# Will this change to a Trainium2 kernel pass its check?

The kernel runs 3 model parts in a row (whispe, codegen350, persimmon) on the 8 cores of one Trainium2 chip. It is written with Tile and Bass and kept as a source tree under src/, which a build step joins into one file. The check builds it, runs it in the instruction-level simulator with the race detector on, and compares the outputs with a reference. The source before the change passes.

## The change

~~~diff
--- a/src/schedule.py
+++ b/src/schedule.py
@@ -97,14 +97,13 @@
     drain(merge, fold)
     c_setup.place(env, c)
     up, p_fold = w_mlp.up(env, w, 2), p_setup.fold(env, p, const)
-    play(up)
+    play((p_fold, 4), (up, 2))
     w_mlp.finish(env, w, 1, 6)
     norm = {b: c_norm.norm_in(env, c, pool, w.y0, b, (4, 7)[b]) for b in (1, 0)}
-    play((p_fold, 2), norm[1], p_fold)
+    play(norm[1], up, norm[1], up)
+    drain(norm[1])
     w_mlp.finish(env, w, 0, 5)
-    play(norm[1], p_fold, norm[0])
-    drain(norm[1])
-    play(norm[0], p_fold)
+    play(norm[0], (p_fold, 2), norm[0], (p_fold, 2))
     drain(norm[0], p_fold, up, w_mlp.down(env, w, 2, part(env, 0)))
 def codegen(env, const, pool, w, c, p):
     project = c_qkv.Project(env, c, pool)
~~~

## Review

The change reorders p_fold, up, norm and two w_mlp.finish steps in src/schedule.py near line 97. This look asks what play, drain and part do and what surrounds the changed lines.

~~~text
$ cat -n src/schedule.py | sed -n '1,80p'
1	from src.codegen350 import attention as c_attention
2	from src.codegen350 import mlp as c_mlp
3	from src.codegen350 import norm_in as c_norm
4	from src.codegen350 import qkv as c_qkv
5	from src.codegen350 import setup as c_setup
6	from src.common.env import ACT, BF16, P, RANKS
7	from src.common.exchange import Exchange
8	from src.common.order import chain, drain, play, weave
9	from src.common.stream import Stream
10	from src.common.vectors import BiasRows
11	from src.persimmon import finish as p_finish
12	from src.persimmon import mlp as p_mlp
13	from src.persimmon import norm_in as p_norm
14	from src.persimmon import setup as p_setup
15	from src.whispe import attention as w_attention
16	from src.whispe import merge as w_merge
17	from src.whispe import mlp as w_mlp
18	from src.whispe import norm_in as w_norm
19	from src.whispe import qkv as w_qkv
20	from src.whispe import setup as w_setup
21	def run(env, stack, const, pool):
22	    env.stream, env.bias = Stream(env), BiasRows(env, const, 1024)
23	    w, c, p = w_setup.load(env, const), c_setup.load_small(env, const), p_setup.load_small(env, const)
24	    c_setup.load(env, c)
25	    env.exchange = Exchange(env, stack, 28)
26	    w_setup.place(env, w)
27	    with env.tc.manual_schedule():
28	        env.consts.warm(env, 26)
29	        att = whispe_front(env, const, pool, w)
30	        w_setup.place_hidden(env, w)
31	        whispe_attention(env, const, pool, w, c, p, att)
32	        whispe_mlp(env, const, pool, w, c, p)
33	        codegen(env, const, pool, w, c, p)
34	        persimmon(env, w, c, p)
35	def part(env, n):
36	    return env.arena.place(f"part{n % 2}", [P, RANKS, 256], BF16)
37	def whispe_front(env, const, pool, w):
38	    norm, project, warm = w_norm.NormIn(env, w, pool), w_qkv.Project(env, w), env.consts.warm
39	    w_setup.turn_gains(env, w, const)
40	    norm.moments(0)
41	    norm.normalize(0)
42	    norm.moments(1)
43	    norm.normalize(1)
44	    for tt in (2, 3, 4):
45	        norm.moments(tt)
46	    norm.turn(0, 2)
47	    warm(env, 2)
48	    norm.affine(0)
49	    w_setup.turn(env, w, const)
50	    norm.normalize(2)
51	    norm.normalize(3)
52	    norm.moments(5)
53	    project.turned("k", 0)
54	    project.turned("q", 0)
55	    project.values(0)
56	    norm.turn(1, 2)
57	    norm.affine(1)
58	    norm.normalize(4)
59	    norm.normalize(5)
60	    project.turned("k", 1)
61	    project.turned("q", 1)
62	    project.values(1)
63	    norm.turn(2, 2)
64	    warm(env, 3)
65	    norm.affine(2)
66	    project.turned("k", 2)
67	    att = w_attention.attention(env, w, pool, (2, 3, 0, 1, 4, 5))
68	    play(att)
69	    project.values(2)
70	    project.turned("q", 2)
71	    return att
72	def whispe_attention(env, const, pool, w, c, p, att):
73	    fold = w_setup.fold(env, w, const)
74	    play((att, 2), fold)
75	    for _ in range(8):
76	        play(att, fold)
77	    c_setup.widen(env, c)
78	    merge = w_merge.merge(env, w, pool, 0)
79	    play(merge, (att, 2))
80	    env.consts.warm(env, 8, 5)
~~~

Line 27 shows a manual schedule. Line 8 of src/schedule.py names src/common/order.py as the source of chain, drain, play and weave. This look asks how play treats a pair such as (p_fold, 4) and an exhausted generator.

~~~text
$ cat -n src/common/order.py | sed -n '1,60p'
1	def play(*line):
2	    for item in line:
3	        stage, n = item if isinstance(item, tuple) else (item, 1)
4	        for _ in range(n):
5	            if hasattr(stage, "__next__"):
6	                next(stage, None)
7	            else:
8	                stage()
9	def drain(*stages):
10	    for stage in stages:
11	        for _ in stage:
12	            pass
13	def chain(*stages):
14	    for stage in stages:
15	        if hasattr(stage, "__next__"):
16	            yield from stage
17	        else:
18	            made = stage()
19	            if hasattr(made, "__next__"):
20	                yield from made
21	            else:
22	                yield
23	def weave(main, *others, every=1, first=0):
24	    rest = chain(*others)
25	    for n, _ in enumerate(main):
26	        if n >= first and (n - first) % every == every - 1:
27	            next(rest, None)
28	    drain(rest)
~~~

Line 99 of the diff calls w_mlp.up and lines below call w_mlp.finish and w_mlp.down, imported from src/whispe/mlp.py. This look asks what each step of up allocates, reads and writes.

~~~text
$ cat -n src/whispe/mlp.py | sed -n '1,80p'
1	from src.common.arena import Banks
2	from src.common.env import ACT, ALU, BF16, F32, P, RANKS
3	from src.common.hot import Hot, hidden_jobs
4	from src.common.mlp import Partial, hidden, total
5	from src.whispe import config as C
6	def up(env, st, b, banks=(0, 1)):
7	    def gelu(t, ps):
8	        env.nc.scalar.activation(st.hid[b][:, t, :], ps, ACT.Gelu_apprx_tanh, bias=st.b_up[:, t : t + 1])
9	    return hidden(env, Banks(env.arena, banks, "w_up"), st.w_up, lambda kt: env.exchange.inbox.h[b][:, :, kt, :], C.HT, gelu)
10	def up_hot(env, st, b):
11	    def gelu(t, engine, ps):
12	        return engine.activation(st.hid[b][:, t, :], ps, ACT.Gelu_apprx_tanh, bias=st.b_up[:, t : t + 1])
13	    src = env.exchange.inbox.h[b]
14	    jobs = hidden_jobs(st.w_up, lambda kt: src[:, :, kt, :], C.HT, gelu)
15	    Hot(env, f"w_up{b}", (0, 1), (env.nc.scalar,)).run(jobs, [st.w_up, src], [st.hid[b], st.b_up])
16	def down(env, st, b, part, banks=(2, 3, 4, 5)):
17	    terms = [(st.w_down[:, ht, :], st.hid[b][:, ht, :]) for ht in range(C.HT)]
18	    yield from Partial(env, Banks(env.arena, banks, "w_dn"), part, C.KT, ("dve", "act")).add(terms, True, True)
19	    env.exchange.scatter(env.exchange.inbox.parts[b][:], part[:].rearrange("p s f -> p (s f)"))
20	def finish(env, st, b, bank):
21	    own = slice(b * C.BLOCK, (b + 1) * C.BLOCK)
22	    ps = env.arena.bank(bank, [P, C.KT, C.BLOCK], F32, "w_sum")
23	    total(env, ps[:], env.exchange.inbox.parts[b][:].rearrange("p r (k i) -> p r k i", i=C.BLOCK), env.consts.ident)
24	    for ct in range(C.KT):
25	        env.bias.onto_features("w.b_down", ps[:, ct, :], ct, True)
26	    env.nc.vector.tensor_tensor(st.y0[:, :, own], ps[:], st.x1[:, :, own], op=ALU.add)
27	def rows_out(env, st, bank):
28	    nc, y0 = env.nc, env.exchange.inbox.y0
29	    ps = env.arena.bank(bank, [C.OWN, C.DIM], BF16, "w_rows")
30	    for kt in range(C.KT):
31	        nc.tensor.transpose(ps[:, kt * P : (kt + 1) * P], st.y0[:, kt, :], env.consts.ident[:])
32	    rows = env.arena.place("w.rows", [C.OWN, C.DIM], BF16)
33	    nc.scalar.copy(rows[:], ps[:])
34	    by_core = y0[:, :].rearrange("(b r i) n -> r b i n", r=RANKS, i=C.BLOCK)
35	    env.exchange.to_zero(y0[:, :], lambda r: by_core[r], rows[:], lambda: nc.sync.dma_start(env.outs[0][:, :], y0[:, :]))
~~~

The diff builds p_fold from p_setup.fold, imported from src/persimmon/setup.py. This look asks what each step of fold reads and writes and how many steps it has.

~~~text
$ cat -n src/persimmon/setup.py | sed -n '1,80p'
1	from src.common.env import ALU, BF16, F32, P
2	from src.common.fold import add_high, fold_bias, scale_high
3	from src.common.vectors import load_rows, turn_rows
4	from src.persimmon import config as C
5	class State:
6	    pass
7	def load_small(env, const):
8	    st = State()
9	    w = lambda n: env.ins["persimmon_" + n]
10	    sec = env.stream.section("persimmon_small")
11	    st.rows, st.spans = load_rows(const, sec, {k: w(k) for k in ("g_m", "b_m", "b_up")}, "p", None)
12	    env.bias.add_load(sec, "p.b_down", w("b_down"), None)
13	    sec.issue()
14	    return st
15	def load(env, st, name, behind=None):
16	    sec = env.stream.section(f"persimmon_{name}")
17	    setattr(st, name, sec.weight(f"p.{name}", env.ins["persimmon_" + name], 8))
18	    sec.issue(behind=behind)
19	def turn(env, st, const):
20	    st.cols = turn_rows(env, const, env.arena.bank(3, [P, 128], BF16, "cols"), st.rows, st.spans, "p")
21	def fold(env, st, const):
22	    ps = env.arena.bank(1, [P, C.HT], F32, "fold")
23	    yield from fold_bias(env, ps, st.w_up, st.cols.exact("b_m"))
24	    st.b_up = const.tile([P, C.HT], F32, name="p_b_up")
25	    env.nc.vector.tensor_tensor(st.b_up[:], ps[:], st.cols.col("b_up"), op=ALU.add)
26	def scale(env, st):
27	    return scale_high(env, st.w_up, st.cols.col("g_m"))
28	def add(env, st):
29	    return add_high(env, st.w_up, st.cols.col("g_m"))
30	def place(env, st):
31	    a = env.arena
32	    st.hid = a.place("p.hid", [P, C.HT, C.TOKENS], BF16)
33	    st.xn_own = a.place("p.xn_own", [P, C.KH, C.BLOCK], BF16)
34	    st.twice = a.place("p.twice", [P, 2, C.KH, C.BLOCK], BF16)
35	    st.x_flat = a.place("p.x_flat", [P, 2, C.TOKENS], BF16)
36	    st.y2 = a.place("p.y2", [P, C.TT, C.COLS], BF16)
~~~

The diff builds norm from c_norm.norm_in, imported from src/codegen350/norm_in.py. This look asks how many steps norm_in has and which memory each one touches.

~~~text
$ cat -n src/codegen350/norm_in.py | sed -n '1,80p'
1	from src.common.env import F32, P
2	from src.common.norms import norm_columns
3	from src.codegen350 import config as C
4	def norm_in(env, st, pool, y0, b, bank):
5	    x, box = y0[:, :, b * C.BLOCK : (b + 1) * C.BLOCK], env.exchange.inbox
6	    sums = env.arena.bank(bank, [P, 2, C.BLOCK], F32, "c_ln")
7	    send = lambda _: env.exchange.gather(box.h[b][:].rearrange("p r k i -> p r (k i)"), st.h_own[:, b, :, :].rearrange("p k i -> p (k i)"))
8	    yield from norm_columns(env, pool, sums, {0: st.h_own[:, b, :, :]}, x, x, C.EPS, send)
~~~

Fold in src/persimmon/setup.py takes bank 1 at line 22 and reads it at line 25, while w_mlp.up defaults to banks (0, 1). Line 1 of src/whispe/mlp.py imports Banks from src/common/arena.py. This look asks how a bank is allocated and released, and whether it waits for a live earlier tile.

~~~text
$ cat -n src/common/arena.py | sed -n '1,80p'
1	from concourse import mybir
2	BANK, FLOAT32 = 2048, mybir.dt.float32
3	BLOCKS = range(3)
4	def _row(base, *items):
5	    out = {}
6	    for name, size in items:
7	        out[name] = (base, size)
8	        base += size
9	    return out
10	def _end(row):
11	    return max(a + n for a, n in row.values())
12	_W1 = _row(0, ("w.w_k", 2048), ("w.w_q", 2048), ("w.w_v", 2048), ("w.w_o", 16384), ("w.w_up", 8192), ("w.w_down", 8192))
13	_W2 = _row(_end(_W1), ("c.w_kqv", 6144), ("c.w_o", 2048), ("c.w_up", 8192), ("c.w_down", 8192))
14	_W3 = _row(_end(_W2), ("p.w_up", 32768), ("p.w_down", 32768))
15	_HID = _row(0, *[(f"w.hid{b}", 2048) for b in BLOCKS])
16	_P_ACT = _row(_W1["w.w_o"][0], ("p.hid", 4096), ("p.xn_own", 512), ("p.twice", 1024))
17	_IN = _row(_end(_W3), ("in.mix0", 1024), ("in.mix1", 512), *[(f"in.h{b}", 4096) for b in BLOCKS], *[(f"in.parts{b}", 4096) for b in BLOCKS], ("in.cols", 1024))
18	_FRONT = _row(_end(_IN), *[(f"w.x{t}", 2048) for t in range(6)], ("w.q0", 1536), ("w.q1", 1536), ("w.k", 1536), ("w.v", 1536), ("w.h", 12288))
19	_SOFT = _row(_end(_IN), *[(f"w.p{i}", 1536) for i in BLOCKS], *[(f"w.pt{i}", 1536) for i in BLOCKS])
20	_C_ACT = _row(_end(_IN), ("c.h_own", 1024), ("c.q0", 1024), ("c.q1", 1024), ("c.k", 1024), ("c.v", 1024), ("c.mix", 1024), ("c.hid", 4096),
21	              *[(f"c.p{i}", 1024) for i in range(2)], *[(f"c.pt{i}", 1024) for i in range(2)], ("c.y1", 1024))
22	_TABLES = _row(_FRONT["w.h"][0], ("c.wide", 2048))
23	_PART = _row(_FRONT["w.h"][0], ("part0", 4096), ("part1", 4096), ("w.rows", 2048), ("c.rows", 2048))
24	_P_PART = _row(_PART["part0"][0], ("part00", 2048), ("part01", 2048), ("part10", 2048), ("part11", 2048))
25	_BACK = _row(_end(_FRONT), ("w.mix0", 1024), ("w.mix1", 512), ("w.x1", 3072), *[(f"w.h2_own{b}", 512) for b in BLOCKS], ("w.y0", 1536), ("w.own", 2048))
26	_P_BACK = _row(_end(_FRONT), ("p.x_flat", 1024), ("p.y2", 1024), ("p.pos0", 1024), ("p.pos1", 1024))
27	PLAN = {**_W1, **_W2, **_W3, **_HID, **_P_ACT, **_IN, **_FRONT, **_SOFT, **_C_ACT, **_TABLES, **_PART, **_P_PART, **_BACK, **_P_BACK}
28	class Arena:
29	    def __init__(self, env, stack):
30	        self.sbuf = stack.enter_context(env.tc.tile_pool(name="arena", bufs=1))
31	        self.psum = stack.enter_context(env.tc.psum_pool(name="banks", bufs=1))
32	    def place(self, name, shape, dtype):
33	        at, size = PLAN[name]
34	        n = {"bfloat16": 2, "float32": 4}[dtype.name]
35	        for d in shape[1:]:
36	            n *= d
37	        assert n <= size, (name, n, size)
38	        return self.sbuf.tile(list(shape), dtype, name=name.replace(".", "_"), offset=at)
39	    def bank(self, first, shape, dtype, name):
40	        return self.psum.tile(list(shape), dtype, name=name, tag=f"bank{first}_{name}", offset=first * BANK)
41	class Banks:
42	    def __init__(self, arena, firsts, name):
43	        self.arena, self.firsts, self.name, self.n = arena, firsts, name, 0
44	    def next(self):
45	        return self.firsts[self.n % len(self.firsts)]
46	    def take(self, shape, dtype):
47	        first = self.next()
48	        self.n += 1
49	        return self.arena.bank(first, shape, dtype, self.name)
50	class Ring:
51	    def __init__(self, arena, names):
52	        self.arena, self.names, self.n = arena, names, 0
53	    def take(self, shape, dtype):
54	        self.n += 1
55	        return self.arena.place(self.names[(self.n - 1) % len(self.names)], shape, dtype)
~~~

Line 4 of src/whispe/mlp.py imports hidden, total and Partial from src/common/mlp.py. This look asks what each step of hidden issues and which bank it takes in which order.

~~~text
$ cat -n src/common/mlp.py | sed -n '1,80p'
1	from src.common.env import F32, P
2	SPAN, BLOCK = 256, 32
3	def hidden(env, banks, w, src, tiles, evacuate):
4	    nc = env.nc
5	    k_tiles = w.shape[1]
6	    for t in range(tiles):
7	        ps = banks.take([P, SPAN], F32)
8	        for kt in range(k_tiles):
9	            nc.tensor.matmul(ps[:], w[:, kt, t * P : (t + 1) * P], src(kt), start=kt == 0, stop=kt == k_tiles - 1)
10	        evacuate(t, ps[:])
11	        yield
12	class Partial:
13	    def __init__(self, env, banks, part, tiles, engines):
14	        self.env, self.part, self.tiles, self.engines = env, part, tiles, engines
15	        self.banks, self.open = banks, {}
16	    def add(self, terms, first, last):
17	        nc = self.env.nc
18	        for pair in range(self.tiles // 2):
19	            ps = self.open.get(pair) or self.banks.take([P, 2, SPAN], F32)
20	            self.open[pair] = ps
21	            for j in range(2):
22	                out = slice((2 * pair + j) * P, (2 * pair + j + 1) * P)
23	                for n, (w, src) in enumerate(terms):
24	                    start = first and n == 0 and j == 0
25	                    nc.tensor.matmul(ps[:, j, :], w[:, out], src, start=start, stop=last and n == len(terms) - 1, skip_group_check=True)
26	            if last:
27	                self._evacuate(pair, ps)
28	            yield
29	    def _evacuate(self, pair, ps):
30	        nc = self.env.nc
31	        dst = self.part[:, :, 2 * pair * BLOCK : (2 * pair + 2) * BLOCK].rearrange("p s (j i) -> p j s i", j=2)
32	        src = ps[:].rearrange("p j (s i) -> p j s i", i=BLOCK)
33	        if self.engines[pair % len(self.engines)] == "act":
34	            nc.scalar.copy(dst, src)
35	        else:
36	            nc.vector.tensor_copy(dst, src)
37	def total(env, ps, parts, ident, more=(), start=True):
38	    terms = [parts[:, r, :] for r in range(8)] + list(more)
39	    for n, term in enumerate(terms):
40	        env.nc.tensor.matmul(ps, ident[:], term, start=start and n == 0, stop=False, skip_group_check=True)
~~~

Line 2 of src/persimmon/setup.py imports fold_bias from src/common/fold.py. This look asks how many steps it yields and how it accumulates in the fold tile.

~~~text
$ cat -n src/common/fold.py | sed -n '1,60p'
1	from src.common.env import ALU, P
2	def fold_bias(env, ps, w, bias):
3	    k_tiles = w.shape[1]
4	    for t in range(w.shape[2] // P):
5	        for kt in range(k_tiles):
6	            env.nc.tensor.matmul(ps[:, t : t + 1], w[:, kt, t * P : (t + 1) * P], bias[:, kt : kt + 1], start=kt == 0, stop=kt == k_tiles - 1)
7	        yield
8	def fold_gain(env, w, gain, engine="dve"):
9	    for kt in range(w.shape[1]):
10	        if engine == "pool":
11	            env.nc.gpsimd.tensor_scalar(w[:, kt, :], w[:, kt, :], gain[:, kt : kt + 1], 1.0, op0=ALU.mult, op1=ALU.mult)
12	        else:
13	            env.nc.vector.tensor_scalar(w[:, kt, :], w[:, kt, :], gain[:, kt : kt + 1], None, op0=ALU.mult)
14	        yield
15	def scale_high(env, w, gain):
16	    half = w.shape[1] // 2
17	    for kt in range(half, 2 * half):
18	        env.nc.gpsimd.tensor_scalar(w[:, kt, :], w[:, kt, :], gain[:, kt : kt + 1], 1.0, op0=ALU.mult, op1=ALU.mult)
19	        yield
20	def add_high(env, w, gain):
21	    half = w.shape[1] // 2
22	    for kt in range(half):
23	        env.nc.vector.scalar_tensor_tensor(w[:, kt, :], w[:, kt, :], gain[:, kt : kt + 1], w[:, kt + half, :], op0=ALU.mult, op1=ALU.add)
24	        yield
~~~

The second step of up takes bank 1, and fold_bias in src/common/fold.py yields once per column tile. Line 40 of src/common/arena.py gives both tiles the same offset and different tags. Open hazards: (a) overlap in bank 1; (b) up writing w.hid2 earlier; (c) norm order. This look asks what the pages of docs/ say on tiles placed at an explicit offset, their release and deadlock.

~~~text
$ grep -rnE 'offset=|overlap|deadlock|manual_schedule' docs
(library or docs, not printed)
~~~

The last grep pointed to docs/trainium-docs/programming-models/02-tile.md lines 29 to 71 for tiles with offsets and line 184 for manual_schedule. This look asks when a write to an older overlapping tile is legal.

~~~text
$ cat -n docs/trainium-docs/programming-models/02-tile.md | sed -n '44,72p'
(library or docs, not printed)
~~~

This look asks what lines 180 to 200 of the same page say on manual_schedule, whose region covers the changed calls (src/schedule.py line 27).

~~~text
$ cat -n docs/trainium-docs/programming-models/02-tile.md | sed -n '180,200p'
(library or docs, not printed)
~~~

The page lines 48 and 184 showed that a first write on shared bytes waits for the last use of the earlier tile, and that each engine keeps program order in the region. Whether the fold tile still has uses after four steps depends on w.shape[2]. This look asks what shard shape src/persimmon/config.py gives for w_up.

~~~text
$ cat -n src/persimmon/config.py | sed -n '1,13p'
1	ALL = ("core_a", "core_b", "hbm")
2	TOKENS, DIM, HIDDEN, EPS = 256, 2048, 8192, 1e-5
3	HALF = 1024
4	BLOCK = 32
5	KH = HALF // 128
6	KT = DIM // 128
7	HT = HIDDEN // 8 // 128
8	COLS = DIM // 8
9	HALF_COLS = COLS // 2
10	TT = TOKENS // 128
11	SHARDS = {
12	    "persimmon_w_up": (None, ALL), "persimmon_b_up": (ALL,), "persimmon_w_down": (ALL, None), "persimmon_b_down": (ALL,),
13	}
~~~

src/persimmon/setup.py line 22 and Banks (0, 1) of src/whispe/mlp.py line 9 are both on bank 1; w.hid2 and c.h_own lie in separate rows of src/common/arena.py. The Tile page gives the release rule. Does the build order the second up step against the unfinished fold?

## Verdict

1. The change moves four fold steps ahead of up and runs two up steps before fold ends; two more up steps come between norm steps.
2. Before: play(up) took one step, on bank 0. The final drain exhausted p_fold before up resumed on bank 1, so fold had its last use, the DVE read at src/persimmon/setup.py line 25, first.
3. Now: p.w_up has 8192 / 8 / 128 = 8 column tiles (src/persimmon/config.py lines 2 and 7), and fold.py line 7 yields after each, so four remain. The second up step takes bank 1 (src/common/arena.py lines 45 to 49), the bank of fold (setup.py line 22).
4. Main risk: the Tile page says that a first write on shared bytes waits for the last use of the earlier tile. PE keeps written order in the manual region (src/schedule.py line 27). The matmul of up waits for fold's line 25, which needs fold's last four columns, whose matmuls stand behind it on PE. This is a cycle; it fires and the scheduler likely reports it.
5. Norm banks 4 and 7 and finish banks 5 and 6 stay apart from banks 0 and 1. The gathers (src/codegen350/norm_in.py line 7) still go norm[1], then norm[0], before the scatter of down (src/whispe/mlp.py line 19).
6. w.hid2 is placed at schedule.py line 30 and read in down, last as before.

Forecast: deadlock.

## The check

~~~text
tile_stack_whispe_codegen350_persimmon.py: 33 modules, 1266 lines
E   concourse.bass_interp.DeadlockException: Deadlock detected!
E   Tile w_up_1629 (needed by I-1630, InstMatmult from src/common/mlp.py:9) is waiting for a slot of tag 'bank1_w_up' of pool 'banks' (bufs=1); live tiles on the bytes of that tag's free slots: fold_1554.
E   If tiles on the same bytes must be live at the same time, give one of them other bytes, for example with offset= or a larger ring window.
Core 0 deadlocked waiting for tile slot w_up_1629 (space=PSUM, bytes=262144, tag=Some("bank1_w_up_banks_105")) in I-1630
(cores stuck: [0]; every core's waits and its program are in check.log)
1 failed
~~~

## Finding the cause

The build output answers yes: w_up waits on bank 1 for the live fold tile, fold_1554. One of the two tiles needs other bytes, for example a free bank for fold. This look asks which bank warm and probe take and what the table helper does, since up now issues Gelu between norm steps.

~~~text
$ cat -n src/common/consts.py | sed -n '1,38p'
1	from concourse.masks import make_causal_mask, make_identity
2	from src.common.env import ALU, BF16, F32, P
3	MASKED = -1e30
4	class Consts:
5	    def __init__(self, env, pool):
6	        nc, self.pool = env.nc, pool
7	        self.ident = pool.tile([P, P], BF16, name="ident")
8	        make_identity(nc, self.ident[:])
9	        self.mask = pool.tile([P, P], BF16, name="causal")
10	        make_causal_mask(nc, self.mask[:], mask_val=MASKED)
11	        self.ones = pool.tile([P, P], BF16, name="ones")
12	        nc.vector.memset(self.ones[:], 1.0)
13	        self.zeros = pool.tile([P, 512], BF16, name="zeros")
14	        nc.vector.memset(self.zeros[:], 0.0)
15	        self.spare, self.one = (pool.tile([P, 1], F32, name=n) for n in ("spare", "one"))
16	        nc.vector.memset(self.one[:], 1.0)
17	        self.minus_half = pool.tile([P, 4], F32, name="minus_half")
18	        nc.vector.memset(self.minus_half[:], -0.5)
19	    def warm(self, env, n, bank=7):
20	        ps = env.arena.bank(bank, [P, 512], F32, "warm") if n else None
21	        for _ in range(n):
22	            env.nc.tensor.matmul(ps[:], self.zeros[:, :P], self.zeros[:], start=True, stop=True)
23	    def table(self, env, func):
24	        env.nc.scalar.activation(self.spare[:], self.minus_half[:, :1], func, scale=0.0, bias=self.one[:])
25	    def probe(self, env, ap, bank=7):
26	        ps = env.arena.bank(bank, [P, ap.shape[1]], F32, "probe")
27	        return env.nc.tensor.matmul(ps[:], self.ident[:], ap, start=True, stop=True)
28	def make_pair_swap(env, pool, ident, heads, head_dim, rotated):
29	    nc = env.nc
30	    swap = pool.tile([P, P], BF16, name="pair_swap")
31	    nc.vector.memset(swap[:], 0.0)
32	    for h in range(heads):
33	        span = slice(h * head_dim, h * head_dim + rotated)
34	        src = ident[:, span].rearrange("p (j two) -> p j two", two=2)
35	        dst = swap[:, span].rearrange("p (j two) -> p j two", two=2)
36	        nc.vector.tensor_copy(dst[:, :, 1], src[:, :, 0])
37	        nc.vector.tensor_scalar(dst[:, :, 0], src[:, :, 1], -1.0, None, op0=ALU.mult)
38	    return swap
~~~

The consts lines are being opened for warm and table. This look asks what check.log prints of the blocked instruction and the fold tile.

~~~text
$ grep -rnE 'fold_1554|w_up_1629|I-1630' check.log
2:Core 0, ins I-1631, InstMatmult from src/common/mlp.py:9 deadlocked waiting for instruction I-1630, InstMatmult from src/common/mlp.py:9 to start in instruction I-1631
126:Core 0, ins I-1690, InstMatmult from src/common/mlp.py:9 deadlocked waiting for instruction I-1630, InstMatmult from src/common/mlp.py:9 to start in instruction I-1690
127:Core 0, ins I-1691, InstMatmult from src/common/mlp.py:9 deadlocked waiting for instruction I-1630, InstMatmult from src/common/mlp.py:9 to start in instruction I-1691
129:Core 0, ins I-1692, InstMatmult from src/common/mlp.py:9 deadlocked waiting for instruction I-1630, InstMatmult from src/common/mlp.py:9 to start in instruction I-1692
132:Core 0, ins I-1693, InstMatmult from src/common/mlp.py:9 deadlocked waiting for instruction I-1630, InstMatmult from src/common/mlp.py:9 to start in instruction I-1693
134:Core 0, ins I-1694, InstMatmult from src/common/mlp.py:9 deadlocked waiting for instruction I-1630, InstMatmult from src/common/mlp.py:9 to start in instruction I-1694
136:Core 0, ins I-1695, InstMatmult from src/common/mlp.py:9 deadlocked waiting for instruction I-1630, InstMatmult from src/common/mlp.py:9 to start in instruction I-1695
138:Core 0, ins I-1696, InstMatmult from src/common/mlp.py:9 deadlocked waiting for instruction I-1630, InstMatmult from src/common/mlp.py:9 to start in instruction I-1696
140:Core 0, ins I-1697, InstMatmult from src/common/mlp.py:9 deadlocked waiting for instruction I-1630, InstMatmult from src/common/mlp.py:9 to start in instruction I-1697
143:Core 0, ins I-1698, InstActivation from src/whispe/mlp.py:8 deadlocked waiting for instruction I-1630, InstMatmult from src/common/mlp.py:9 to start in instruction I-1698
1528:Core 0, ins I-2294, InstRemoteDMABroadcastHostgenTriggerAnt from src/common/exchange.py:25 deadlocked waiting for instruction I-1630, InstMatmult from src/common/mlp.py:9 to complete in instruction I-2294
1554:Core 0, ins I-2295, InstRemoteWaitInc from src/common/exchange.py:26 deadlocked waiting for instruction I-1630, InstMatmult from src/common/mlp.py:9 to complete in instruction I-2295
4371:Core 0, ins I-4046, BassTilePoolBoundary (release boundary of pool banks) from src/main.py:14 deadlocked waiting for instruction I-1630, InstMatmult from src/common/mlp.py:9 to complete in instruction I-4046
5080:Core 0, ins I-4047, BassTilePoolBoundary (release boundary of pool arena) from src/main.py:14 deadlocked waiting for instruction I-1630, InstMatmult from src/common/mlp.py:9 to complete in instruction I-4047
6885:Core 0, ins I-4217, BassTileRelease from test_sim_stack_whispe_codegen350_persimmon.py::865 deadlocked waiting for instruction I-1630, InstMatmult from src/common/mlp.py:9 to complete in instruction I-4217
[cut]
~~~

src/common/consts.py lines 19 and 25 put warm and probe on bank 7 by default, and table takes no bank. check.log shows I-1630, the first matmul of the second up step, held by the slot of tag bank1_w_up. Does the build order the kernel with fold on bank 2, which up, both norms and both finish calls leave free there?

The message names w_up_1629, needed by I-1630 (src/common/mlp.py line 9), waiting for tag bank1_w_up while fold_1554 is live. The fold tile is placed on bank 1 at src/persimmon/setup.py line 22, and up alternates banks 0 and 1 (src/whispe/mlp.py lines 6 and 9). The new call play((p_fold, 4), (up, 2)) at src/schedule.py line 100 issues four of the eight column tiles, then two up steps. The second up step needs bank 1, but fold's last use, the DVE read at setup.py line 25, needs the four columns whose matmuls stand behind I-1630 in PE's written order. Each therefore waits for the other. Before the change, fold ended before the second up step.

~~~diff
--- a/src/persimmon/setup.py
+++ b/src/persimmon/setup.py
@@ -19,7 +19,7 @@
 def turn(env, st, const):
     st.cols = turn_rows(env, const, env.arena.bank(3, [P, 128], BF16, "cols"), st.rows, st.spans, "p")
 def fold(env, st, const):
-    ps = env.arena.bank(1, [P, C.HT], F32, "fold")
+    ps = env.arena.bank(2, [P, C.HT], F32, "fold")
     yield from fold_bias(env, ps, st.w_up, st.cols.exact("b_m"))
     st.b_up = const.tile([P, C.HT], F32, name="p_b_up")
     env.nc.vector.tensor_tensor(st.b_up[:], ps[:], st.cols.col("b_up"), op=ALU.add)
~~~

The check likely passes. Bank 2 was last used by the w_dn tiles issued before fold, the norm steps use banks 4 and 7, the finish calls 6 and 5, and up 0 and 1. The next w_dn tile on bank 2 comes after p_fold is drained.

~~~text
tile_stack_whispe_codegen350_persimmon.py: 33 modules, 1266 lines
Relative error of output 0 in the simulator: 3.471e-03
Relative error of output 1 in the simulator: 5.095e-03
Relative error of output 2 in the simulator: 5.961e-03
1 passed
~~~

## Why

The changed play((p_fold, 4), (up, 2)) in src/schedule.py issues four of fold's eight column tiles, then two up steps. The fold tile sat on bank 1 (src/persimmon/setup.py line 22), and the second up step takes a w_up tile on bank 1 too. Inside the manual schedule, its first matmul, I-1630, stood on PE ahead of fold's last four columns, which the read at setup.py line 25 needs. The build stopped with w_up_1629 waiting for a slot while fold_1554 was live. Moving only fold to bank 2 let the changed order pass, which bears out the shared bank as the cause.

In these runs, persimmon's fold and this up sharing bank 1 held when fold was drained before up's second step and failed when that step came mid-fold; with fold on bank 2, the interleaved order held.

Read before the verdict: src/schedule.py:1-80, src/common/order.py:1-60, src/whispe/mlp.py:1-80, src/persimmon/setup.py:1-80, src/codegen350/norm_in.py:1-80, src/common/arena.py:1-80, src/common/mlp.py:1-80, src/common/fold.py:1-60, docs/trainium-docs/programming-models/02-tile.md:44-72, docs/trainium-docs/programming-models/02-tile.md:180-200, src/persimmon/config.py:1-13.
